# Will this change to a Trainium2 kernel pass its check?

The kernel runs 3 model parts in a row (t5enc, olmod, granited) on the 8 cores of one Trainium2 chip. It is written with Tile and Bass and kept as a source tree under src/, which a build step joins into one file. The check builds it, runs it in the instruction-level simulator with the race detector on, and compares the outputs with a reference. The source before the change passes.

## The change

~~~diff
--- a/src/common/stream.py
+++ b/src/common/stream.py
@@ -6,6 +6,7 @@
     part: Any = None
     piece: int | None = None
     hold: int = 0
+    soon: int = 0
     lanes: int = 0
 class Stream:
     LANES = 10
@@ -13,7 +14,7 @@
         self.tc, self.nc = tc, tc.nc
         self.ring = [tc.alloc_semaphore(f"lane{n}") for n in range(self.LANES)]
         self.lanes, self.lane = self.LANES, -1
-        self.payloads = tc.alloc_semaphore("payloads")
+        self.payloads, self.next_payloads = tc.alloc_semaphore("payloads"), tc.alloc_semaphore("next_payloads")
         self.log = []
     def run(self, name, loads):
         count, done, moves = [0] * self.LANES, {}, []
@@ -31,6 +32,8 @@
         sp = self.nc.sync
         if load.hold:
             sp.wait_ge(self.payloads, load.hold)
+        if load.soon:
+            sp.wait_ge(self.next_payloads, load.soon)
         if before:
             sp.wait_ge(sem, before)
         out = load.tile[:] if load.part is None else load.part
@@ -42,6 +45,8 @@
             self.log.append(self.nc.sync.dma_start(out=load.part, in_=load.src, **kw).ins.name)
     def payload_sent(self):
         self.nc.gpsimd.nop().then_inc(self.payloads, 1)
+    def payload_soon(self):
+        self.nc.vector.nop().then_inc(self.next_payloads, 1)
     def vectors(self, name, moves, scattered=None):
         nc, sem = self.nc, self.tc.alloc_semaphore(name)
         tiles = list({id(t): t for t, _, _ in moves}.values())
--- a/src/granited/attn.py
+++ b/src/granited/attn.py
@@ -58,11 +58,11 @@
     a, b = (
         x.rearrange("p (n h t d) -> p d t h n", h=2, t=2, d=2) for x in (mx[0:64, 0:128], L.part[:])
     )
+    L.stream.payload_soon()
     for d in range(2):
         half = mt[64 * d : 64 * d + 64].rearrange("p t (h n) -> p t h n", h=2)
         nc.vector.tensor_tensor(half, a[:, d], b[:, d], op=ALU.add)
     L.ex.gather(("mix", l), L.got["mix", l][:], mt[:].rearrange("p t b -> p (t b)"))
-    L.stream.payload_sent()
 def attend(L, l):
     softmax(L, scores(L))
     transpose_weights(L)
--- a/src/granited/config.py
+++ b/src/granited/config.py
@@ -10,8 +10,9 @@
 KTW = 264
 LANES = {0: 8}
 PIECE = 1024
-O_BEHIND = (4, 0, 0)
-HOLDS = {12: 3, 16: 4, 37: 5, 42: 6, 50: 7, 57: 8, 73: 9, 79: 10, 87: 11, 93: 12, 109: 13, 116: 14}
+O_BEHIND = (6, 0, 0)
+HOLDS = {12: 3, 16: 4}
+SOON = {33: 1, 36: 2, 46: 3, 50: 4, 68: 5, 72: 6, 81: 7, 84: 8, 102: 9, 108: 10}
 SPEC = {
     "g_m": (None, EVERY),
     "w_q": (None, None, EVERY),
--- a/src/granited/loads.py
+++ b/src/granited/loads.py
@@ -3,7 +3,7 @@
 from src.common.layout import by_tile, span
 from src.common.rope import angle_moves
 from src.common.stream import Load
-from src.granited.config import HOLDS, LANES, LAYERS, O_BEHIND, OWN, PIECE
+from src.granited.config import HOLDS, LANES, LAYERS, O_BEHIND, OWN, PIECE, SOON
 def rows_of(L, l):
     rows = {
         n: L.ins[n][l].rearrange("(r q t) n -> q r (t n)", r=8, t=4 if n == "w_down" else 2)
@@ -43,8 +43,9 @@
         t = L.w[layer, key] = ring.tile([128, *shape], BF16, "w_" + key)
         for where, src in moves:
             n = L.loads = L.loads + 1
+            when = dict(hold=HOLDS.get(n, 0), soon=SOON.get(n, 0), lanes=LANES.get(n, 0))
             piece = None if key in ("kv", "q", "v", "o") else PIECE
-            loads.append(Load(t, src, t[:, where], piece=piece, hold=HOLDS.get(n, 0), lanes=LANES.get(n, 0)))
+            loads.append(Load(t, src, t[:, where], piece=piece, **when))
     L.stream.run(f"granited_{l}_{upto}", loads)
 def vectors(L):
     split = "l (q t) -> q l t"
--- a/src/granited/mlp.py
+++ b/src/granited/mlp.py
@@ -21,11 +21,11 @@
     side_by_side(nc, outs, columns, range(5, 16), start=False)
     nc.scalar.activation(L.th[:], gu[:, 0:128], ACTF.Tanh, scale=rh)
     nc.vector.scalar_tensor_tensor(L.ga[:], L.th[:], 1.0, gu[:, 0:128], op0=ALU.add, op1=ALU.mult)
+    L.stream.payload_soon()
     nc.vector.scalar_tensor_tensor(L.hid[:], L.ga[:], rr, gu[:, 128:256], op0=ALU.mult, op1=ALU.mult)
     ht = L.ht_ring.tile([128, 128], BF16, "ht")
     nc.vector.transpose(ht[:], L.hid[:].rearrange("p (f t) -> p t f", t=4))
     L.ex.gather(("hid", l), L.got["hid", l][:], ht[:])
-    L.stream.payload_sent()
 def down(L, l):
     y, hid = L.ps.bank("yd"), L.got["hid", l]
     for t in range(2):
--- a/src/granited/residual.py
+++ b/src/granited/residual.py
@@ -29,11 +29,11 @@
     nc = L.nc
     pay = L.pay_ring.tile([128, 64], BF16, "pay")
     half = gain(L.half_gains, L.sent)
+    L.stream.payload_soon()
     for t in range(2):
         s = slice(B * t, B * t + B)
         plus(nc, pay[:, s], y[:, s], half[:, t : t + 1], L.gx[:, s])
     L.ex.gather((kind, l), L.got[kind, l][:], pay[:])
-    L.stream.payload_sent()
     x = L.x_ring.tile([128, 64], F32, "resid")
     plus(nc, x[:], y, 0.5, L.x[:])
     L.x = x
~~~

## Review

The diff adds a second semaphore, next_payloads, raised on the vector queue, and a wait on it in the stream of src/common/stream.py. What does the whole file do with the waits, the lane counts and the order of the sync queue?

~~~text
$ cat -n src/common/stream.py | sed -n '1,80p'
1	from contextlib import nullcontext
2	from typing import Any, NamedTuple
3	class Load(NamedTuple):
4	    tile: Any
5	    src: Any
6	    part: Any = None
7	    piece: int | None = None
8	    hold: int = 0
9	    lanes: int = 0
10	class Stream:
11	    LANES = 10
12	    def __init__(self, tc):
13	        self.tc, self.nc = tc, tc.nc
14	        self.ring = [tc.alloc_semaphore(f"lane{n}") for n in range(self.LANES)]
15	        self.lanes, self.lane = self.LANES, -1
16	        self.payloads = tc.alloc_semaphore("payloads")
17	        self.log = []
18	    def run(self, name, loads):
19	        count, done, moves = [0] * self.LANES, {}, []
20	        for load in loads:
21	            self.lanes = load.lanes or self.lanes
22	            lane = self.lane = (self.lane + 1) % self.lanes
23	            moves.append((load, self.ring[lane], count[lane]))
24	            count[lane] += 16
25	            done.setdefault((self.ring[lane], count[lane]), []).append(load.tile)
26	        with self.tc.tile_critical(name=name, done=done) as section:
27	            for load, sem, before in moves:
28	                self._start(load, sem, before)
29	        self.log.append(section.name)
30	    def _start(self, load, sem, before):
31	        sp = self.nc.sync
32	        if load.hold:
33	            sp.wait_ge(self.payloads, load.hold)
34	        if before:
35	            sp.wait_ge(sem, before)
36	        out = load.tile[:] if load.part is None else load.part
37	        kw = {} if load.piece is None else {"max_dma_last_dim": load.piece}
38	        sp.dma_start(out=out, in_=load.src, **kw).then_inc(sem, 16)
39	    def plain(self, *loads):
40	        for load in loads:
41	            kw = {} if load.piece is None else {"max_dma_last_dim": load.piece}
42	            self.log.append(self.nc.sync.dma_start(out=load.part, in_=load.src, **kw).ins.name)
43	    def payload_sent(self):
44	        self.nc.gpsimd.nop().then_inc(self.payloads, 1)
45	    def vectors(self, name, moves, scattered=None):
46	        nc, sem = self.nc, self.tc.alloc_semaphore(name)
47	        tiles = list({id(t): t for t, _, _ in moves}.values())
48	        short = nc.allow_non_contiguous_dma(reason=scattered) if scattered else nullcontext()
49	        with short, self.tc.tile_critical(name=name, done={(sem, 16 * len(moves)): tiles}) as section:
50	            for _, part, src in moves:
51	                nc.scalar.dma_start(out=part, in_=src).then_inc(sem, 16)
52	        self.log.append(section.name)
53	    def own(self, out, src):
54	        self.log.append(self.nc.gpsimd.dma_start(out=out, in_=src).ins.name)
~~~

Lines 18 to 38 show that the waits sit on the sync queue inside a critical section, ahead of the load's dma_start, and that the lane counts restart at 0 per section. From payload_sent and HOLDS in the diff: who increments the payload semaphore over the whole of src/, and which loads carry a hold in each phase?

~~~text
$ grep -rnE 'payload|HOLDS|hold=|O_BEHIND|next_payloads|stream\.(run|plain|own)|Stream\(|L\.loads|\.loads\b|\.sent\b|\.log\b' src
src/olmod/down.py:37:    L.stream.payload_sent()
src/olmod/down.py:55:    L.stream.payload_sent()
src/olmod/config.py:27:GATE_UP_HOLDS, DOWN_HOLDS = {6: 1}, (2, 2, 2, 2, 2, 2)
src/olmod/attn.py:57:    L.stream.payload_sent()
src/olmod/loads.py:5:from src.olmod.config import D, DC, DOWN_HOLDS, EARLY, FL, GATE_UP_HOLDS, GU, HD, HL, LANES, NG, NJ, NL, PIECE, SHORT
src/olmod/loads.py:17:    L.stream.run("olmod_qkv", [Load(t, src, piece=SHORT, lanes=EARLY) for t, src in zip(L.wqkv, srcs)])
src/olmod/loads.py:21:        L.stream.plain(*[Load(None, flat[:, n, :], t, piece=SHORT) for n, t in enumerate(tiles)])
src/olmod/loads.py:29:    L.stream.run(f"olmod_{name}{len(tiles)}", loads)
src/olmod/loads.py:36:    L.stream.run("olmod_wo", [Load(L.wo, by_partition(L.ins["w_o"]), piece=PIECE)])
src/olmod/loads.py:45:            hold = 0 if k else GATE_UP_HOLDS.get(n, 0)
src/olmod/loads.py:46:            loads.append(Load(t, src[2 * (n // 2) + k], t[:, k], piece=PIECE, hold=hold, lanes=LANES))
src/olmod/loads.py:47:    L.stream.run(f"olmod_gate_up{upto}", loads)
src/olmod/loads.py:52:    holds = iter(DOWN_HOLDS)
src/olmod/loads.py:57:        loads.append(Load(t, src, piece=piece, hold=next(holds)))
src/olmod/loads.py:67:    L.stream.run("olmod_down", loads)
src/olmod/residual.py:22:    L.stream.payload_sent()
src/schedule.py:78:        see_all(kit.tc, kit.nc.sync, kit.stream.log, ex.log)
src/common/handover.py:5:    kit.stream.own(own, x[:, bass.ds(kit.rank * width, width)])
src/common/kit.py:7:        self.stream = Stream(tc)
src/common/stream.py:16:        self.payloads = tc.alloc_semaphore("payloads")
src/common/stream.py:17:        self.log = []
src/common/stream.py:29:        self.log.append(section.name)
src/common/stream.py:33:            sp.wait_ge(self.payloads, load.hold)
src/common/stream.py:42:            self.log.append(self.nc.sync.dma_start(out=load.part, in_=load.src, **kw).ins.name)
src/common/stream.py:43:    def payload_sent(self):
src/common/stream.py:44:        self.nc.gpsimd.nop().then_inc(self.payloads, 1)
src/common/stream.py:52:        self.log.append(section.name)
src/common/stream.py:54:        self.log.append(self.nc.gpsimd.dma_start(out=out, in_=src).ins.name)
src/common/exchange.py:16:        self.log = []
src/common/exchange.py:20:            self.sem, self.owed, self.sent = {}, {}, {}
src/common/exchange.py:31:        self.sent.setdefault(key, []).append(self.cc.last_trigger)
src/common/exchange.py:32:        self.log.append(self.cc.last_trigger.ins.name)
src/common/exchange.py:33:    def arrive(self, key, aps, hold=False):
src/common/exchange.py:35:        self.log.append(mark.ins.name)
src/common/exchange.py:53:        for trigger in self.sent[key]:
src/granited/config.py:13:O_BEHIND = (4, 0, 0)
src/granited/config.py:14:HOLDS = {12: 3, 16: 4, 37: 5, 42: 6, 50: 7, 57: 8, 73: 9, 79: 10, 87: 11, 93: 12, 109: 13, 116: 14}
src/granited/mlp.py:28:    L.stream.payload_sent()
src/granited/attn.py:65:    L.stream.payload_sent()
src/granited/loads.py:6:from src.granited.config import HOLDS, LANES, LAYERS, O_BEHIND, OWN, PIECE
(57 lines in all)
~~~

The sites that raise payloads outside Granited are src/olmod/down.py 37 and 55, attn.py 57 and residual.py 22; the holds 3 and 4 that remain in HOLDS depend on their number. Hazards named: payloads may never reach 4, next_payloads may lag a load it gates, O_BEHIND may reorder a ring slot, and the final sweep may miss sems. How often and in which order does the schedule run the phases?

~~~text
$ grep -rnE . src/schedule.py
1:from src.common.handover import keep_rows
2:from src.common.order import see_all
3:from src.common.script import Runner
4:from src.granited import steps as granited
5:from src.granited.config import B as GRANITED_ROWS
6:from src.olmod import steps as olmod
7:from src.olmod.config import B as OLMOD_ROWS
8:from src.olmod.config import HD as NEW_WIDTH
9:from src.olmod.config import NG as NEW_GROUPS
10:from src.t5enc import plan
11:from src.t5enc import steps as t5enc
12:START = """
13:    B6 T0 U0 B1 T1 U1 B1 K0 T2 R0 K1 E0 R1 U2 E1 T3 K2 R2 E2 U3 T4 K3 R3 U4 E3 T5 K4 R4 K5 E4 U5
14:    R5 E5 Q0 V0
15:"""
16:ATTENTION = """
17:    S0 Q2 S1 Q1 P0 V5 S2 V1 P1 V4 S3 V3 P2 S4 V2 P3 S5 A0 Q3 A1 N0 P4 M0 A2 P5 S6 Q4 S7 A3 N1
18:    Q5 P6 M1 S8 A4 Y0 P7 A5 S9 N2 O0 P8 A6 X0 S10 H1 A7 M2 N3 P9 S11 O1
19:"""
20:LAST_ATTENTION = """
21:    A8 M3 A9 N4 P10 Y3 P11 X1 M4 A10 A11 F00 N5 O2 O3 M5
22:"""
23:FIRST_HIDDEN = """
24:    F01 X2 F02 F03 X3 O4 O5 X4 F04 X5
25:"""
26:FEED_FORWARD = """
27:    olmod.allocate olmod.load_qkv G1 D0 olmod.rows J0 G2 Z0 D1 olmod.load_keys:8 J1 G3 Z1 D2 I0
28:    olmod.x W0 olmod.load_keys:9 J2 G4 Z2 D3 I1 W1 olmod.load_keys:10 olmod.turn_x J3 olmod.rotation
29:    G5 Z3 olmod.load_keys:12 olmod.load_values:7 olmod.queries olmod.masks olmod.squares olmod.gain
30:    olmod.tables D4 I2 W2 olmod.new_values D5 I3 olmod.no_keys W3 olmod.no_values
31:    olmod.place_values olmod.load_values:12 olmod.load_output olmod.load_gate_up:2
32:"""
33:KEYS = """
34:    olmod.rotate olmod.keys:0,1,2 olmod.open_scores olmod.keys:3 olmod.norm_qk olmod.keys:4
35:    olmod.place_qk olmod.keys:5 olmod.scores:0 Z4 olmod.keys:6,7 olmod.load_gate_up:3 olmod.scores:1
36:    olmod.keys:8,9 olmod.load_gate_up:4 Z5
37:"""
38:OLMOD = """
39:    keys:10,11 load_gate_up:5 scores:2 load_gate_up:8 t5enc.W4 t5enc.W5 values load_down
40:    granited.allocate mix granited.vectors granited.load_early granited.constants output
(79 lines in all)
~~~

The holds printed in src/granited/config.py line 14 are indexed by the load number, and src/granited/loads.py reads them together with O_BEHIND. In what order does src/granited/loads.py number the loads, which ring slots do they fill, and where does O_BEHIND shift a load?

~~~text
$ cat -n src/granited/loads.py | sed -n '1,75p'
1	from concourse import bass
2	from src.common.base import BF16
3	from src.common.layout import by_tile, span
4	from src.common.rope import angle_moves
5	from src.common.stream import Load
6	from src.granited.config import HOLDS, LANES, LAYERS, O_BEHIND, OWN, PIECE
7	def rows_of(L, l):
8	    rows = {
9	        n: L.ins[n][l].rearrange("(r q t) n -> q r (t n)", r=8, t=4 if n == "w_down" else 2)
10	        for n in ("w_k", "w_v", "w_q", "w_gate", "w_up", "w_down")
11	    }
12	    if l == 0:
13	        for n in ("w_k", "w_v", "w_q"):
14	            rows[n] = L.ins[n][0].rearrange("(q r t) n -> q r (t n)", q=128, r=8)
15	    return rows
16	def quarters(rows, src):
17	    n = rows // 4
18	    return [(span(i, 1, n), src[:, span(i, 1, n)]) for i in range(rows // n)]
19	def tiles(L, l):
20	    ins, rows = L.ins, rows_of(L, l)
21	    k = ins["k_past"][l].rearrange("(i b) o (h s) e -> (b h) i (o s e)", i=2, h=8)
22	    v = ins["v_past"][l].rearrange("(w c) o (h s) e -> (c h) w (o s e)", c=2, h=64)
23	    for n in range(2):
24	        yield f"k{n}", L.k_ring, (1, 2048), [(slice(0, 1), k[:, n : n + 1])]
25	    yield "kv", L.kv_ring, (2, 8, 128), [(0, rows["w_k"]), (1, rows["w_v"])]
26	    yield "q", L.q_ring, (8, 512), quarters(8, rows["w_q"])
27	    yield "v", L.v_ring, (16, 256), quarters(16, v)
28	    for n in range(8):
29	        if n == O_BEHIND[l]:
30	            yield "o", L.o_ring, (16, 256), quarters(16, by_tile(ins["w_o"][l]))
31	        sides = enumerate(("w_gate", "w_up"))
32	        yield f"gu{n}", L.gu_ring, (2, 1, 1024), [(m, rows[w][:, n : n + 1]) for m, w in sides]
33	    for n in range(4):
34	        parts = [(slice(i, i + 1), rows["w_down"][:, 2 * n + i : 2 * n + i + 1]) for i in range(2)]
35	        yield f"d{n}", L.d_ring, (2, 1024), parts
36	def begin(L):
37	    L.w, L.loads = {}, -1
38	    L.in_order = ((l, *tile) for l in range(LAYERS) for tile in tiles(L, l))
39	def until(L, l, upto):
40	    loads = []
41	    while (l, upto) not in L.w:
42	        layer, key, ring, shape, moves = next(L.in_order)
43	        t = L.w[layer, key] = ring.tile([128, *shape], BF16, "w_" + key)
44	        for where, src in moves:
45	            n = L.loads = L.loads + 1
46	            piece = None if key in ("kv", "q", "v", "o") else PIECE
47	            loads.append(Load(t, src, t[:, where], piece=piece, hold=HOLDS.get(n, 0), lanes=LANES.get(n, 0)))
48	    L.stream.run(f"granited_{l}_{upto}", loads)
49	def vectors(L):
50	    split = "l (q t) -> q l t"
51	    gain0 = L.ins["g_a"][0].rearrange("(q j) -> q j", q=128)
52	    moves = angle_moves(L.angles, L.ins, 32, 4)
53	    moves += [(L.gain0, L.gain0[:], gain0), (L.gains, L.gains[:, 1], L.ins["g_m"].rearrange(split, t=2))]
54	    L.stream.vectors("granited_vectors", moves)
55	def own_gains(L):
56	    own = L.ins["g_a"][:, bass.ds(L.kit.rank * OWN, OWN)]
57	    L.stream.own(L.gains[:, 0], own.rearrange("l (q t) -> q l t", t=2))
~~~

The generator numbers 40 loads for a layer: k 0-1, kv 2-3, q 4-7, v 8-11, then gu and o, then d 32-39, with o moved from 20-23 to 24-27 in layer 0. The first schedule lines did not yet show the Granited order. In which order do lines 38 to 79 call the loads and the phases?

~~~text
$ cat -n src/schedule.py | sed -n '38,79p'
38	OLMOD = """
39	    keys:10,11 load_gate_up:5 scores:2 load_gate_up:8 t5enc.W4 t5enc.W5 values load_down
40	    granited.allocate mix granited.vectors granited.load_early granited.constants output
41	    granited.own_gains granited.rope residual hidden down settle sum granited.keys:0,0,1,2
42	    result
43	"""
44	GRANITED = """
45	    x load:0 tables first_x project:0 attend:0 out:0
46	    load:1 mlp:0 tables keys:1,0 down:0 next:1 keys:1,1,2,3 project:1 attend:1 out:1
47	    load:2 mlp:1 tables keys:2,0 down:1 next:2 keys:2,1,2,3 project:2 attend:2 out:2
48	    mlp:2 down:2
49	"""
50	def program(kit, t5, ol, gr):
51	    ex, arena = kit.ex, kit.arena
52	    run = Runner({
53	        "t5enc": t5enc.steps(t5),
54	        "olmod": olmod.steps(ol) | {"x": lambda: keep_rows(kit.nc, plan.out_rows(t5, OLMOD_ROWS), ol.xn[:])},
55	        "granited": granited.steps(gr) | {"x": lambda: granited.take_x(gr, ol.res[0:GRANITED_ROWS, :])},
56	    })
57	    t5enc.open_layer(t5)
58	    ol.ss_all = plan.next_landing(t5, 2 * OLMOD_ROWS)
59	    ol.v_new = plan.done_rows(t5, [NEW_GROUPS, NEW_WIDTH])
60	    ol.spare = plan.spare(t5)
61	    run("t5enc", START)
62	    t5enc.late_constants(t5)
63	    with ex.block(plan.block(t5)):
64	        plan.attention_banks(t5)
65	        run("t5enc", ATTENTION)
66	        t5.ring = arena.banks("t5enc last attention")
67	        run("t5enc", LAST_ATTENTION)
68	        t5.ring = arena.banks("t5enc first hidden")
69	        run("t5enc", FIRST_HIDDEN)
70	        t5.ring, t5.down_ring, t5.sums_ring = (arena.banks(f"t5enc {n}") for n in ("ffn", "down", "sums"))
71	        run("t5enc", FEED_FORWARD)
72	        t5.sums_ring = ol.tp
73	        run("t5enc", KEYS)
74	    with ex.block(ol.block):
75	        run("olmod", OLMOD)
76	    with ex.block(gr.block):
77	        run("granited", GRANITED)
78	        see_all(kit.tc, kit.nc.sync, kit.stream.log, ex.log)
79	        run("granited", "finish")
~~~

The generator in src/granited/loads.py takes its tiles from rings named k_ring, kv_ring, q_ring, v_ring, gu_ring, o_ring and d_ring. How many slots has each ring, where in the source does each part of until() get called, and which lines read the tiles in L.w?

~~~text
$ grep -rnE '_ring\b|until\(|L\.w\[|O_BEHIND|SLOTS|LAYERS|load_early|B = |Ring\(' src/granited
src/granited/config.py:2:LAYERS = 3
src/granited/config.py:3:B = 32
src/granited/config.py:13:O_BEHIND = (4, 0, 0)
src/granited/mlp.py:7:    y, wo, mix = L.ps.bank("yo"), L.w[l, "o"], L.got["mix", l]
src/granited/mlp.py:16:        return x_tile(xa, i), L.w[l, f"gu{i // 2}"][:, :, 0, at : at + 128]
src/granited/mlp.py:25:    ht = L.ht_ring.tile([128, 128], BF16, "ht")
src/granited/mlp.py:34:                L.w[l, f"d{j // 8}"][:, j // 4 % 2, 256 * (j % 4) + t : 256 * (j % 4) + 256 : 2],
src/granited/attn.py:43:    nc, vsb, mx = L.nc, L.w[l, "v"], L.ps.bank("mx")
src/granited/attn.py:56:    mt = L.mt_ring.tile([128, 2, B], BF16, "mt")
src/granited/plan.py:4:from src.granited.config import B, D, E, KTW, LAYERS, OWN
src/granited/plan.py:11:    L.kv_ring.places.append(a.take(SLOT))
src/granited/plan.py:14:    L.kt_ring = Ring(L.arena.tile, [g.take(KT), f.take(KT)])
src/granited/plan.py:20:    ring = lambda *places: Ring(L.arena.tile, places)
src/granited/plan.py:23:    L.d_ring, v1 = ring(*d.slots(SLOT, 8)), a.take(2 * SLOT)
src/granited/plan.py:24:    L.gu_ring = ring(*gate_up, d.take(SLOT), e.take(SLOT))
src/granited/plan.py:25:    L.kv_ring = ring(e.take(SLOT))
src/granited/plan.py:28:    L.k_ring = ring(*e.slots(SLOT, 2))
src/granited/plan.py:29:    L.q_ring, L.v_ring, L.o_ring = ring(q0, q1), ring(v0, v1), ring(o)
src/granited/plan.py:36:    L.gains, L.half_gains = z("gains", [2, LAYERS, 2]), z("half_gains", [2, LAYERS, 2], F32)
src/granited/plan.py:46:    for l in range(LAYERS):
src/granited/plan.py:56:    spaced = lambda: Ring(L.arena.tile, z.slots(256, 2))
src/granited/plan.py:57:    L.pay_ring, L.mt_ring, L.ht_ring, L.row_ring = (spaced() for _ in range(4))
src/granited/plan.py:58:    L.x_ring = z.ring([64], F32)
src/granited/plan.py:64:    L.junk_ring = z.ring([B], F32)
src/granited/steps.py:47:        "load_early": lambda: loads.until(L, 0, "q"),
src/granited/steps.py:48:        "load": lambda l: loads.until(L, l, "d3"),
src/granited/loads.py:6:from src.granited.config import HOLDS, LANES, LAYERS, O_BEHIND, OWN, PIECE
src/granited/loads.py:24:        yield f"k{n}", L.k_ring, (1, 2048), [(slice(0, 1), k[:, n : n + 1])]
src/granited/loads.py:25:    yield "kv", L.kv_ring, (2, 8, 128), [(0, rows["w_k"]), (1, rows["w_v"])]
src/granited/loads.py:26:    yield "q", L.q_ring, (8, 512), quarters(8, rows["w_q"])
src/granited/loads.py:27:    yield "v", L.v_ring, (16, 256), quarters(16, v)
src/granited/loads.py:29:        if n == O_BEHIND[l]:
src/granited/loads.py:30:            yield "o", L.o_ring, (16, 256), quarters(16, by_tile(ins["w_o"][l]))
src/granited/loads.py:32:        yield f"gu{n}", L.gu_ring, (2, 1, 1024), [(m, rows[w][:, n : n + 1]) for m, w in sides]
src/granited/loads.py:35:        yield f"d{n}", L.d_ring, (2, 1024), parts
src/granited/loads.py:38:    L.in_order = ((l, *tile) for l in range(LAYERS) for tile in tiles(L, l))
src/granited/loads.py:39:def until(L, l, upto):
src/granited/loads.py:43:        t = L.w[layer, key] = ring.tile([128, *shape], BF16, "w_" + key)
src/granited/qkv.py:8:    L.kt = L.kt_ring.tile([128, 16, KTW], BF16, "kt")
src/granited/qkv.py:17:            keys = [L.w[l, f"k{i}"][:, 0, E * (first + s) : E * (first + s) + E] for s, i in at]
(49 lines in all)
~~~

Phases run load:0, attend:0, out:0, load:1, mlp:0, so each load call has its own section, numbered by layer. Holds 3 and 4 of loads 12 and 16 now depend on src/olmod alone, where four payload_sent sites were printed. Does each site's function run once or more in the OLMOD script?

~~~text
$ grep -rnE '^def |payload_sent|ex\.gather|range\(|residual|settle|hidden|lambda|add_half' src/olmod
src/olmod/down.py:9:def down_block(L, half, f, q):
src/olmod/down.py:10:    for n in range(2):
src/olmod/down.py:16:def down(L, blocks):
src/olmod/down.py:18:        L.ps_z = [[L.ps.tile([128, 512], F32, "ps_z") for q in range(2)] for n in range(2)]
src/olmod/down.py:20:        for q in range(2):
src/olmod/down.py:22:def finish_down(L):
src/olmod/down.py:26:        for f in range(FH):
src/olmod/down.py:27:            for q in range(2):
src/olmod/down.py:32:            for q in range(2):
src/olmod/down.py:37:    L.stream.payload_sent()
src/olmod/down.py:38:def sum_partials(L):
src/olmod/down.py:44:        part = lambda r, n: (eye[:B, :B], L.z_all[:, r, span(n, 1)])
src/olmod/down.py:45:        c.step(side_by_side(nc, ps, part, range(N_CORES)), "added")
src/olmod/down.py:48:        for n in range(2):
src/olmod/down.py:54:    L.ex.gather("d", L.d_all[:], L.d_mine[:])
src/olmod/down.py:55:    L.stream.payload_sent()
src/olmod/config.py:12:PAIRED = [slice(at + f, at + 256, 2) for at in (0, 256) for f in range(2)]
src/olmod/mlp.py:5:def gate_up(L, half, chunks):
src/olmod/mlp.py:7:        L.ps_gu = [L.ps.tile([128, HC], F32, "ps_gu") for _ in range(2)]
src/olmod/mlp.py:11:        L.nc, outs, lambda c, n: (L.x1t[:, c, :], (L.wg, L.wu)[n][c][:, cols]), chunks,
src/olmod/mlp.py:14:def silu_product(L, half):
src/olmod/mlp.py:17:def transpose_hidden(L, half):
src/olmod/mlp.py:19:    bank = [tp[:, f, :] for f in range(FH)], tp[:]
src/olmod/attn.py:7:def keys_transpose(L, g):
src/olmod/attn.py:10:    for k, j0 in enumerate(range(0, NJ, n)):
src/olmod/attn.py:12:        bank = [ps[:, j, :] for j in range(n)], ps[:]
src/olmod/attn.py:14:def open_scores(L):
src/olmod/attn.py:15:    L.ps_s = [L.ps.tile([128, 512 if k < 4 else 128], F32, "ps_s") for k in range(5)]
src/olmod/attn.py:16:    a = L.mask_a[:].rearrange("p s i -> p (s i)")
src/olmod/attn.py:19:        for t in range(NT):
src/olmod/attn.py:21:def scores(L, rnd):
src/olmod/attn.py:24:        for t in range(NT):
src/olmod/attn.py:28:def softmax(L):
src/olmod/attn.py:33:def transpose_weights(L):
src/olmod/attn.py:34:    perm = L.perm[:].rearrange("p s t i -> p (s t i)")
src/olmod/attn.py:37:        bank = [ps[:, j, :] for j in range(j1 - j0)], ps[:]
src/olmod/attn.py:39:def denominators(L):
src/olmod/attn.py:42:    column_to_rows(L.nc, ps[:], [L.den[:]], L.perm_f[:].rearrange("p s t i -> p (s t i)"))
src/olmod/attn.py:44:def weighted_values(L, g):
src/olmod/attn.py:49:    accumulate(L.nc, L.ps_mix[:, cols], [(v[j], L.et[:, j, cols]) for j in range(NJ1)])
(201 lines in all)
~~~

Whether a vector nop may be moved by the scheduler decides if soon counts name the payloads meant, and whether waits inside a section can block earlier work. Which lines in lib/concourse treat nop, tile_critical and the semaphore pool?

~~~text
$ grep -rnE 'def (nop|tile_critical|alloc_semaphore|_?schedul|_?exit_critical|add_instruction)|class .*Critical|out of semaphores|NUM_SEM' lib/concourse
(library or docs, not printed)
~~~

The list stopped at 40 of 201 lines: both down.py sites stand once, outside a loop by indentation, in finish_down and sum_partials, while the callers and the other two sites were not shown. In which functions do the four sites stand, which step calls each, and does any run more than once?

~~~text
$ grep -rnE 'payload_sent|ex\.gather|^ +"(mix|residual|hidden|down|sum|settle|result|output|values|load_down)":|(def|[ .(])(finish_down|sum_partials|send_mix|exchange_mix|mix|residual|add_residual)\(|^ +(attn|residual|down|mlp)\.' src/olmod
src/olmod/down.py:22:def finish_down(L):
src/olmod/down.py:37:    L.stream.payload_sent()
src/olmod/down.py:38:def sum_partials(L):
src/olmod/down.py:54:    L.ex.gather("d", L.d_all[:], L.d_mine[:])
src/olmod/down.py:55:    L.stream.payload_sent()
src/olmod/attn.py:56:    L.ex.gather("a", L.a_all[:], L.a_mine[:])
src/olmod/attn.py:57:    L.stream.payload_sent()
src/olmod/steps.py:13:        attn.keys_transpose(L, g)
src/olmod/steps.py:15:    attn.softmax(L)
src/olmod/steps.py:16:    attn.transpose_weights(L)
src/olmod/steps.py:18:        attn.weighted_values(L, g)
src/olmod/steps.py:20:            attn.denominators(L)
src/olmod/steps.py:21:def mix(L):
src/olmod/steps.py:22:    attn.mix_to_rows(L)
src/olmod/steps.py:26:    residual.output_projection(L)
src/olmod/steps.py:27:    residual.residual_on_pe(L)
src/olmod/steps.py:31:    residual.first_residual(L)
src/olmod/steps.py:34:    residual.first_residual_rows(L)
src/olmod/steps.py:35:    mlp.gate_up(L, 0, range(DC))
src/olmod/steps.py:36:    mlp.silu_product(L, 0)
src/olmod/steps.py:37:    mlp.gate_up(L, 1, range(DC // 2))
src/olmod/steps.py:38:    mlp.transpose_hidden(L, 0)
src/olmod/steps.py:39:    mlp.gate_up(L, 1, range(DC // 2, DC))
src/olmod/steps.py:40:    mlp.silu_product(L, 1)
src/olmod/steps.py:42:    down.down(L, range(3))
src/olmod/steps.py:43:    mlp.transpose_hidden(L, 1)
src/olmod/steps.py:44:    down.down(L, range(3, FH))
src/olmod/steps.py:56:        "load_down": lambda: loads.down(L),
src/olmod/steps.py:75:        "values": lambda: cached_values(L),
src/olmod/steps.py:76:        "mix": lambda: mix(L),
src/olmod/steps.py:77:        "output": lambda: output(L),
src/olmod/steps.py:78:        "residual": lambda: first_residual(L),
src/olmod/steps.py:79:        "hidden": lambda: hidden(L),
src/olmod/steps.py:80:        "down": lambda: down.finish_down(L),
src/olmod/steps.py:81:        "settle": lambda: settle(L),
src/olmod/steps.py:82:        "sum": lambda: down.sum_partials(L),
src/olmod/steps.py:83:        "result": lambda: residual.second_residual(L),
src/olmod/qkv.py:27:    L.ex.gather("ss", L.ss_all, L.ss_mine[:], ONE_ROW)
src/olmod/residual.py:21:    L.ex.gather("b", L.b_all[:], L.b_mine[:])
src/olmod/residual.py:22:    L.stream.payload_sent()
~~~

The library search pointed to tile_rust.pyi line 849 for tile_critical and line 734 for alloc_semaphore. It did not show how nops or waits are ordered. Which lines of the docs state how Tile orders instructions of one engine, nops, critical sections and manual semaphores?

~~~text
$ grep -rnE 'tile_critical|[Nn]op\b|program order|reorder|priority|semaphore.*(limit|pool|256)|out of order' docs
(library or docs, not printed)
~~~

The OLMOD script runs mix, output, residual, down and sum once each; finish_down and sum_partials hold two sites, attn.py line 57 and residual.py line 22 the other two, likely making 4. The docs search pointed to programming-models/02-tile.md lines 110 to 140: can an order-free vector nop move, and what guards a slot inside a section?

~~~text
$ cat -n docs/trainium-docs/programming-models/02-tile.md | sed -n '108,168p'
(library or docs, not printed)
~~~

Line 153 of 02-tile.md says that, with done=, Tile has a body instruction wait for what was done before on the tensors that it reads or writes, and holds later code, where it depends on what the body does with a tile listed in done=, until that tile's value is reached. Line 110 leaves the order of ready instructions to the default scheduler; src/main.py line 14 wraps the whole program in tc.manual_schedule(), so here the vector nop keeps its written place in its queue. Printed lines of src/granited/plan.py name the slots: which bytes do gu, o, d and landings share, and with whom?

~~~text
$ cat -n src/granited/plan.py | sed -n '1,70p'
1	from src.common.arena import Ring
2	from src.common.base import BF16, F32, KIB, P
3	from src.common.exchange import Block
4	from src.granited.config import B, D, E, KTW, LAYERS, OWN
5	SLOT = 4 * KIB
6	KT = 16 * KTW * 2
7	def allocate(L):
8	    a, b, c, d, e, f, g, h = (L.arena.zone(z) for z in "abcdefgh")
9	    slots(L, a, b, c, d, e)
10	    last = a.take(D * 2)
11	    L.kv_ring.places.append(a.take(SLOT))
12	    sending(L, a)
13	    constants(L, e)
14	    L.kt_ring = Ring(L.arena.tile, [g.take(KT), f.take(KT)])
15	    landings(L, f, last)
16	    attention(L, h, f)
17	    mlp(L, g, f)
18	    L.pk, L.ps = L.arena.banks("granited keys"), L.arena.banks("granited")
19	def slots(L, a, b, c, d, e):
20	    ring = lambda *places: Ring(L.arena.tile, places)
21	    q0, q1 = a.take(2 * SLOT), e.take(2 * SLOT)
22	    gate_up = [*b.slots(SLOT, 6), *a.slots(SLOT, 2), *c.slots(SLOT, 5), d.take(SLOT)]
23	    L.d_ring, v1 = ring(*d.slots(SLOT, 8)), a.take(2 * SLOT)
24	    L.gu_ring = ring(*gate_up, d.take(SLOT), e.take(SLOT))
25	    L.kv_ring = ring(e.take(SLOT))
26	    v0, o = e.slots(2 * SLOT, 2)
27	    e.take(512)
28	    L.k_ring = ring(*e.slots(SLOT, 2))
29	    L.q_ring, L.v_ring, L.o_ring = ring(q0, q1), ring(v0, v1), ring(o)
30	def constants(L, z):
31	    L.qpad, L.ptb = z("qpad", [4, 160]), z("ptb", [4, 128])
32	    L.vnew, L.pnew, L.knew = z("vnew", [P]), z("pnew", [P]), z("knew", [B])
33	    L.rot, L.turn = z("rot", [2, P]), z("turn", [E], F32)
34	    L.angles, L.cs = z("angles", [2, P], parts=1), z("cs", [2], F32)
35	    L.gain0 = z("gain0", [16])
36	    L.gains, L.half_gains = z("gains", [2, LAYERS, 2]), z("half_gains", [2, LAYERS, 2], F32)
37	    L.hot, L.stack = z("hot", [B]), z("stack", [B])
38	    L.stack32, L.eye = z("stack32", [B], F32), z("eye", [E], F32)
39	    L.x_own = z("x_own", [OWN], parts=B)
40	    at = z.next
41	    L.xa0, L.sq0 = z("xa_0", [8, 64]), z("sq_0", [512])
42	    L.osb = L.arena.tile("osb", [B, P, 2], BF16, at)
43	    L.eps = z("eps", [1], F32)
44	def landings(L, z, last):
45	    L.got = {}
46	    for l in range(LAYERS):
47	        for kind, shape in (("xa", [8, 64]), ("mix", [8, 64]), ("xm", [8, 64]), ("hid", [8, 128])):
48	            if kind == "xa" and l == 0:
49	                continue
50	            L.got[kind, l] = z(f"{kind}{l}", shape)
51	    for kind, l in [key for key in L.got if key[0][0] == "x"]:
52	        L.got[kind + "_ss", l] = L.arena.tile(f"{kind}{l}_ss", [8, 2 * B], BF16, z.take(256))
53	    L.got["last", 0] = L.arena.tile("in_last", [B, 8, OWN], BF16, last)
54	    L.block = Block([t[:] for t in L.got.values()], len(L.got))
55	def sending(L, z):
56	    spaced = lambda: Ring(L.arena.tile, z.slots(256, 2))
57	    L.pay_ring, L.mt_ring, L.ht_ring, L.row_ring = (spaced() for _ in range(4))
58	    L.x_ring = z.ring([64], F32)
59	def attention(L, z, small):
60	    L.p, L.part = z("p", [KTW]), z("part", [P], F32, E)
61	    L.lr, L.r = z("lr", [B], F32), z("r", [B], F32)
62	    L.kvs, L.qt = z("kvs", [P]), z("qt", [64])
63	    L.diag, L.hotp = z("diag", [P]), z("hotp", [B])
64	    L.junk_ring = z.ring([B], F32)
65	    L.st, L.st2 = small("st", [8], F32), small("st2", [8], F32)
66	def mlp(L, z, small):
67	    L.th, L.ga, L.hid = z("th", [P], F32), z("ga", [P], F32), z("hid", [P])
68	    L.gx, L.sq = z("gx", [64], F32), z("sq", [64])
69	    L.lastx = small("lastx", [64])
70	    L.stm = small("stm", [8], F32)
~~~

The plan lines answered the byte question: gu has 16 slots, d 8, kv 2 and o one; slots and landings are taken apart (landings in zone f, in_last in a separate take of zone a). Argued from the printed lines: the gate cycles and, as likely, the count of four and the turns of the ring slots. Open: the semaphore pool and the internals of arena.tile. Does the changed kernel pass the check?

## Verdict

1. The change moves o of layer 0 from loads 20-23 to 24-27, drops the Granited payload counts, and gates ten loads on a new semaphore raised by vector nops.
2. Old holds 3 and 4 remain. The OLMOD script runs mix, output, residual, down and sum once each, and the four payload_sent sites are in src/olmod attn.py 57, residual.py 22, down.py 37 and 55. The total is likely 4, so load 16 is released without Granited; callers of attn.py 57 and residual.py 22 were not opened.
3. Gate cycle: the sends of mix, xm and hid in layer 0 and then of xa for layer 1 likely raise 1 to 4, gating loads 33, 36, 46 and 50. The attention needs loads 0-11, out needs 24-27, gate and up end at 31, down ends at 39. Layer 1 raises 5 to 8 against 68, 72, 81 and 84, after loads to 51, 55, 71 and 79. Layer 2 raises 9 and 10 against 102 and 108, after 91 and 95. No gate blocks its own signal.
4. The vector nop keeps its written place, since src/main.py runs the whole program inside tc.manual_schedule(). The waits on it likely set only the pacing: with done=, Tile still adds the body's waits for what was done before on the tensors that the body's instructions use, and the waits on lane counts for later readers of the listed tiles.
5. Slots: load:1 fills gu slots 8-15 and d slots 4-7; load:2 reuses the first ones after mlp:0 and down:0. Landings use other takes.
6. The lane counts restart per section, while the lane index runs on. The semaphore pool was not read; one more likely fits. The gate cycle weighs most and comes out free.

Forecast: passes.

## The check

~~~text
tile_stack_t5enc_olmod_granited.py: 50 modules, 2242 lines
Relative error of output 0 in the simulator: 4.475e-03
Relative error of output 1 in the simulator: 6.725e-03
Relative error of output 2 in the simulator: 7.580e-03
1 passed
~~~

## What the pass rests on

The check passed with relative errors of 4.475e-03, 6.725e-03 and 7.580e-03. The count under load 16 was only argued as likely 4: Granited no longer raises payloads, so four OLMOD sites must meet the hold. With the increment at src/olmod/down.py line 55 taken away, does the wait for 4 hang?

The increment after the gather of d in sum_partials, src/olmod/down.py line 55, is the fourth and last on payloads once the change has removed the Granited ones. Load 16, the gate part of gu2 in layer 0, holds the sync queue until payloads reaches 4. Without this increment the count should stop at 3, so load 16 and each load behind it in that queue should never start, the matrix products on those weights should wait on their lane semaphores, and the kernel should deadlock.

~~~diff
--- a/src/olmod/down.py
+++ b/src/olmod/down.py
@@ -52,5 +52,4 @@
             c.step(square_half(L, L.d_mine, ps, n), "packed" if n else "squared")
             c.step(gain_half(L, L.d_mine, ps, 1, 1 - n), "packed" if n else "scaled")
     L.ex.gather("d", L.d_all[:], L.d_mine[:])
-    L.stream.payload_sent()
 
~~~

Likely a deadlock: payloads should stop at 3 on each core and the sync queue should wait for 4 ahead of load 16. Likely the simulator stops the run and names the payloads semaphore, rather than the build refusing the kernel.

~~~text
tile_stack_t5enc_olmod_granited.py: 50 modules, 2241 lines
E   concourse.bass_interp.DeadlockException: Deadlock detected!
Core 2 deadlocked waiting for Sem111 (payloads), sem=3 is_ge 4 in I-5750
Core 2 deadlocked waiting for Sem101 (lane0), sem=224 is_ge 256 in I-23023
Core 2 deadlocked waiting for Sem160 (PE_88), sem=2515 is_ge 2547 in I-6079
Core 2 deadlocked waiting for Sem155 (DVE_88), sem=288 is_ge 304 in I-23041
Core 2 deadlocked waiting for Sem155 (DVE_88), sem=288 is_ge 290 in I-6081
(cores stuck: [0, 1, 2, 3, 4, 5, 6, 7]; every core's waits and its program are in check.log)
1 failed
~~~

## Why

The changed kernel passed. Granited no longer raises payloads, but HOLDS keeps load 12 at 3 and load 16 at 4, each as a wait on the sync queue ahead of the load's dma_start. Four payload_sent sites in src/olmod (attn.py, residual.py and two in down.py) still raise the semaphore. With the increment in sum_partials removed, the run deadlocked: core 2 waited for payloads, sem=3 is_ge 4, and all eight cores were stuck. That run bears out this count alone. The runs do not isolate the next_payloads gates in SOON, the later place of the o loads in layer 0, or the reuse of ring slots.

In these runs, the wait for payloads to reach 4 was met with the four OLMOD increments present, and hung with one of them removed and no Granited increment left.

Read before the verdict: src/common/stream.py:1-80, src/granited/loads.py:1-75, src/schedule.py:38-79, docs/trainium-docs/programming-models/02-tile.md:108-168, src/granited/plan.py:1-70.
